# Will this change to a Trainium2 kernel pass its check?

The kernel runs 3 model parts in a row (vitl, musicgen, llama1b) on the 8 cores of one Trainium2 chip. It is written with Tile and Bass and kept as a source tree under src/, which a build step joins into one file. The check builds it, runs it in the instruction-level simulator with the race detector on, and compares the outputs with a reference. The source before the change passes.

## The change

~~~diff
--- a/src/common/arena.py
+++ b/src/common/arena.py
@@ -2,7 +2,7 @@
 KB = 1024
 WEIGHTS = 112 * KB
 CONSTS = WEIGHTS
-STATE = CONSTS + 7 * KB
+STATE = CONSTS + 8 * KB
 END = 206 * KB
 BANKS = 8
 class Arena:
--- a/src/common/attend.py
+++ b/src/common/attend.py
@@ -59,8 +59,8 @@
     nc.tensor.wait_ge(s.dve, n.dve + 8)
     for b in range(NT):
         fold(1, b)
-    for h in range(2):
-        weigh(h).then_inc(s.pe, 1)
+    weigh(0)
+    weigh(1).then_inc(s.pe, 1)
     def maxima(h, i):
         w = 128 * (i + 1) if causal else T
         nc.vector.wait_ge(s.pe, n.pe + 3 * h + i + 1)
@@ -75,11 +75,7 @@
     maxima(1, 1)
     maxima(1, 2)
     topT_out(1)
-    for h in range(2):
-        H = slice(64 * h, 64 * h + 64)
-        nc.vector.wait_ge(s.pe, n.pe + 16 + h)
-        nc.vector.reciprocal(sb["rec"][H, :], k.ps[H, 6, :T]).then_inc(s.dve, 1)
-    nc.vector.wait_ge(s.dve, n.dve + 10)
+    nc.vector.wait_ge(s.act, n.act + 9)
     nc.vector.tensor_tensor(by_token(sb["mixT"][:]), natural(k.ps[:, 5, :T]), natural(sb["rec"][:]), ALU.mult).then_inc(s.dve, 1)
     nc.scalar.wait_ge(s.pe, n.pe + 7)
     nc.scalar.copy(v[:], narrow(k, 7)[:, 0:T].rearrange("p (i e) -> p i e", i=NT)).then_inc(s.act, 1)
@@ -87,5 +83,9 @@
         for b in range(NT):
             nc.scalar.wait_ge(s.pe, n.pe + 9 + 4 * h + b)
             nc.scalar.activation(p[:, h, b, lo(b) :], k.ps[:, KEYED[h][b], lo(b) : T], ACT.Exp, scale=SCALE).then_inc(s.act, 1)
-    return n._replace(pe=n.pe + 17, act=n.act + 7, dve=n.dve + 11)
+    nc.scalar.wait_ge(s.pe, n.pe + 16)
+    nc.scalar.activation(sb["rec"][:], k.ps[:, 6, :T], ACT.Ln).then_inc(s.act, 1)
+    nc.scalar.wait_ge(s.act, n.act + 8)
+    nc.scalar.activation(sb["rec"][:], sb["rec"][:], ACT.Exp, scale=-1.0).then_inc(s.act, 1)
+    return n._replace(pe=n.pe + 16, act=n.act + 9, dve=n.dve + 9)
 
--- a/src/common/consts.py
+++ b/src/common/consts.py
@@ -5,7 +5,7 @@
 TABLE, _END = arena.stack(arena.CONSTS, [
     ("ident", [128, 128], BF), ("mask_qk", [128, 128], BF), ("mask_kq", [128, 128], BF), ("ones", [128, 64], BF),
     ("picks", [128, NT, 64], BF), ("half2", [2, 2, 64], BF), ("sel8", [8, 4, 2, 64], BF), ("minus3", [3, 3, 128], BF),
-    ("minus8", [8, 8, 128], BF), ("pick16", [128, 32], BF), ("odd", [128, 2, 32], BF), ("neghalf", [128, 1], FP)])
+    ("minus8", [8, 8, 128], BF), ("pick16", [128, 32], BF), ("odd", [128, 2, 32], BF), ("neghalf", [128, 1], FP), ("zeros", [128, 512], BF)])
 assert _END <= arena.STATE
 def diagonal(nc, t, pattern, value):
     nc.gpsimd.affine_select(t, t, pattern, ALU.not_equal, value, base=0, channel_multiplier=1)
@@ -26,13 +26,14 @@
         t = g.affine_select(c[name][:], c[name][:], [[-q, 128]], ALU.is_ge, NEG, base=0, channel_multiplier=q)
     t.then_inc(s.gp, 1)
     v = nc.vector
+    v.memset(c["zeros"][:], 0.0).then_inc(s.dve, 1)
     v.memset(c["ones"][:], 1.0)
     for name in ("mixall0", "mixall1"):
         v.memset(c[name][:, 384:], 0.0)
     for name in ("picks", "pick16", "odd", "own"):
         t = v.memset(c[name][:], 0.0)
     t.then_inc(s.dve, 1)
-    v.wait_ge(s.dve, n.dve + 1)
+    v.wait_ge(s.dve, n.dve + 2)
     v.wait_ge(s.gp, n.gp + 2)
     with nc.allow_low_precision("sums of one 1 and zeros"):
         for i in range(NT):
@@ -42,5 +43,5 @@
         src = c["ident"][:, 64 * h : 64 * h + 32].rearrange("p (i j o) -> p i j o", i=2, o=2)[:, :, :, 1]
         t = v.tensor_copy(c["odd"][:, h, :16].rearrange("p (i j) -> p i j", j=8), src)
     t.then_inc(s.dve, 1)
-    return n._replace(gp=n.gp + 3, dve=n.dve + 2)
+    return n._replace(gp=n.gp + 3, dve=n.dve + 3)
 
--- a/src/common/mlp.py
+++ b/src/common/mlp.py
@@ -1,10 +1,11 @@
-from src.common import exchange
+from src.common import exchange, warm
 from src.common.norm_rows import PIECE_TILES
 from src.common.sems import AG_SLOTS, RING, RS_SLOTS
 from src.common.shapes import D, HALF, NT, T, by_token, natural
 DOWN = (7, 1, 2, 3, 4, 5)
 def up(k, n, w, first, parts, piece, leave):
     nc, sb, s = k.nc, k.sb, k.s
+    warm.idle(k, 14)
     nc.tensor.wait_ge(s.dve, n.dve)
     for a in range(2):
         slot = (piece + a) % AG_SLOTS
@@ -45,6 +46,8 @@
         if piece + i >= RS_SLOTS:
             nc.gpsimd.wait_ge(s.rs_free, 16 * ((piece + i) // RS_SLOTS))
         exchange.scatter(k, sb[f"rs{slot}"][:], sb["part"][:, i, :], s.rs[slot], "R (S j) c -> S (R j) c")
+    nc.tensor.wait_ge(s.dve, n.dve + 1)
+    warm.idle(k, 12)
     return n._replace(pe=n.pe + 6, act=n.act + 3, dve=n.dve + 3, tx=n.tx + 3)
 def collect(k, n, piece, tell):
     nc, sb, s = k.nc, k.sb, k.s
--- a/src/common/norm_rows.py
+++ b/src/common/norm_rows.py
@@ -1,30 +1,35 @@
+from src.common import warm
 from src.common.shapes import ALU, HALF, OWN
 PIECE_TILES = ((0, 1, 4, 5), (2, 3, 6, 7))
-def run(k, n, src, ready, eps, gain, shift, mine):
+def run(k, n, src, ready, eps, gain, shift, mine, vectors=()):
     nc, sb, s = k.nc, k.sb, k.s
     st, mv, hg, scale = (sb[c] for c in ("stats", "mv", "hg", "scale"))
     up, low = slice(64, 128), slice(0, 64)
     v = nc.vector
-    for sem, value in ready:
-        v.wait_ge(sem, value)
+    v.wait_ge(*ready)
+    if vectors:
+        v.wait_ge(*vectors)
+        nc.tensor.wait_ge(*vectors)
     v.bn_stats(st[:, 0:6], src).then_inc(s.dve, 1)
     v.wait_ge(s.dve, n.dve + 1)
     v.tensor_copy(st[low, 6:12], st[up, 0:6]).then_inc(s.dve, 1)
     v.wait_ge(s.dve, n.dve + 2)
     v.bn_aggr(mv[low, 0:2], st[low, :]).then_inc(s.dve, 1)
     v.wait_ge(s.dve, n.dve + 3)
-    v.tensor_scalar(mv[low, 2:3], mv[low, 1:2], eps, None, ALU.add)
     v.tensor_copy(mv[up, 0:1], mv[low, 0:1]).then_inc(s.dve, 1)
     v.wait_ge(s.dve, n.dve + 4)
     v.scalar_tensor_tensor(hg[:], src, mv[:, 0:1], gain, ALU.subtract, ALU.mult).then_inc(s.dve, 1)
-    v.wait_ge(s.gp, n.gp + 1)
+    v.wait_ge(s.gp, n.gp + 2)
     v.tensor_copy(mv[up, 3:4], mv[low, 3:4]).then_inc(s.dve, 1)
     v.wait_ge(s.dve, n.dve + 6)
     v.tensor_scalar(scale[:], sb["ident"][:], mv[:, 3:4], None, ALU.mult).then_inc(s.dve, 1)
-    nc.gpsimd.wait_ge(s.dve, n.dve + 4)
+    nc.gpsimd.wait_ge(s.dve, n.dve + 3)
+    nc.gpsimd.tensor_scalar(mv[low, 2:3], mv[low, 1:2], eps, None, ALU.add).then_inc(s.gp, 1)
+    nc.gpsimd.wait_ge(s.gp, n.gp + 1)
     nc.gpsimd.tensor_tensor(mv[low, 3:4], mv[low, 2:3], sb["neghalf"][low, :], ALU.pow).then_inc(s.gp, 1)
     for a in range(2):
         nc.tensor.matmul(k.ps[:, 1 + a, 0:256], lhsT=shift, rhs=sb["sel8"][:, 2 * a : 2 * a + 2, :, :].rearrange("q k n l -> q (k n l)"), start=True, stop=False)
+    warm.idle(k, 9)
     nc.tensor.wait_ge(s.dve, n.dve + 7)
     for a in range(2):
         for b in range(2):
@@ -38,7 +43,7 @@
     nc.scalar.copy(*out(0)).then_inc(s.act, 1)
     v.wait_ge(s.pe, n.pe + 2)
     v.tensor_copy(*out(1)).then_inc(s.dve, 1)
-    return n._replace(pe=n.pe + 2, act=n.act + 1, dve=n.dve + 8, gp=n.gp + 1)
+    return n._replace(pe=n.pe + 2, act=n.act + 1, dve=n.dve + 8, gp=n.gp + 2)
 def keep(k, n, src):
     nc, sb, s = k.nc, k.sb, k.s
     nc.scalar.copy(sb["hi"][:], src).then_inc(s.act, 1)
--- a/src/common/stream.py
+++ b/src/common/stream.py
@@ -4,6 +4,9 @@
     n: int
     dst: Any
     src: Any
+def check(loads):
+    assert [x.n for x in loads] == list(range(len(loads)))
+    return loads
 def issue(k, loads, after=()):
     for sem, value in after:
         k.nc.sync.wait_ge(sem, value)
--- /dev/null
+++ b/src/common/warm.py
@@ -0,0 +1,6 @@
+BANK = 7
+def idle(k, products, bank=BANK):
+    z = k.sb["zeros"]
+    for _ in range(products):
+        k.nc.tensor.matmul(k.ps[:, bank, :], lhsT=z[:, 0:128], rhs=z[:], start=True, stop=True)
+
--- a/src/llama1b/norm.py
+++ b/src/llama1b/norm.py
@@ -1,4 +1,4 @@
-from src.common import exchange
+from src.common import exchange, warm
 from src.common.shapes import ALU
 from src.llama1b import config as cfg
 def gain(k, n):
@@ -30,6 +30,7 @@
     v.tensor_copy(mv[up, 3:4], mv[low, 3:4]).then_inc(s.dve, 1)
     v.wait_ge(s.dve, n.dve + 6)
     v.tensor_scalar(sb["scale"][:, 0:32].rearrange("p (h t) -> p h t", h=2), sb["odd"][:, :, :16], mv[:, 3:4], None, ALU.mult).then_inc(s.dve, 1)
+    warm.idle(k, 10)
     nc.tensor.wait_ge(s.dve, n.dve + 7)
     for q in range(4):
         t = nc.tensor.matmul(k.ps[:, 1, 32 * q : 32 * q + 32], lhsT=y1[:, 128 * q : 128 * q + 128], rhs=sb["scale"][:, 0:32], start=True, stop=True)
--- a/src/llama1b/plan.py
+++ b/src/llama1b/plan.py
@@ -12,8 +12,9 @@
 assert BACK_END <= plan.TABLE["rec"][2]
 GAIN, END = arena.stack(plan.LAYERS + 21 * KB, [("gv", [16, 128], BF), ("gcol", [128, 16], FP)])
 TABLE = WEIGHTS | FRONT | BACK | GAIN
-def loads(k, name, at, src):
-    return parts(at, k.sb[name][:], tiles(k.io[src]), 4)
+def loads(k):
+    rows = ((cfg.GATE, "l_wgate", "gate"), (cfg.UP, "l_wup", "up"), (cfg.DOWN, "l_wdn", "down"))
+    return [x for at, name, c in rows for x in parts(at, k.sb[name][:], tiles(k.io["llama1b_w_" + c]), 4)]
 def vectors(k):
     return [(k.sb["gv"][:], k.io["llama1b_g_m"].rearrange("(k p) -> k p", p=128))]
 
--- a/src/musicgen/attention.py
+++ b/src/musicgen/attention.py
@@ -1,9 +1,10 @@
-from src.common import attend, exchange, qkv
+from src.common import attend, exchange, qkv, warm
 from src.common.gather import arrivals, tile
 from src.common.norm_rows import PIECE_TILES
 from src.musicgen import config as cfg
 def run(k, n):
     s, sb = k.s, k.sb
+    warm.idle(k, 14)
     n = qkv.run(k, n, ("m_wq", "m_wk", "m_wv"), cfg.WQ, lambda kk: tile(k, cfg.GATHER_IN, kk), PIECE_TILES[0] + PIECE_TILES[1], arrivals(k, cfg.GATHER_IN))
     n = attend.run(k, n, causal=True)
     k.nc.gpsimd.wait_ge(s.dve, n.dve)
--- a/src/musicgen/cross.py
+++ b/src/musicgen/cross.py
@@ -58,10 +58,12 @@
                 nc.tensor.matmul(k.ps[H, 3, 48 * r : 48 * r + 48], lhsT=kv[:, r, 1, H], rhs=cp[:, r, h, :], start=True, stop=True)
             t = nc.tensor.matmul(k.ps[H, 4, 192 * b : 192 * b + 192].rearrange("p (r l) -> p r l", r=4), lhsT=sb["ones"][:], rhs=cp[:, 4 * b : 4 * b + 4, h, :], start=True, stop=True)
     t.then_inc(s.pe, 1)
-    nc.vector.wait_ge(s.pe, n.pe + 6)
-    flat = lambda t: t[:].rearrange("p r l -> p (r l)")
-    nc.vector.reciprocal(flat(sb["crec"]), k.ps[:, 4, 0:384]).then_inc(s.dve, 1)
-    nc.vector.wait_ge(s.dve, n.dve + 4)
-    nc.vector.tensor_tensor(sb["cmix"][:, 0:384], k.ps[:, 3, 0:384], flat(sb["crec"]), ALU.mult).then_inc(s.dve, 1)
-    return n._replace(pe=n.pe + 6, act=n.act + 2, dve=n.dve + 5)
+    flat = sb["crec"][:].rearrange("p r l -> p (r l)")
+    nc.scalar.wait_ge(s.pe, n.pe + 6)
+    nc.scalar.activation(flat, k.ps[:, 4, 0:384], ACT.Ln).then_inc(s.act, 1)
+    nc.scalar.wait_ge(s.act, n.act + 3)
+    nc.scalar.activation(flat, flat, ACT.Exp, scale=-1.0).then_inc(s.act, 1)
+    nc.vector.wait_ge(s.act, n.act + 4)
+    nc.vector.tensor_tensor(sb["cmix"][:, 0:384], k.ps[:, 3, 0:384], flat, ALU.mult).then_inc(s.dve, 1)
+    return n._replace(pe=n.pe + 6, act=n.act + 4, dve=n.dve + 4)
 
--- a/src/musicgen/mlp.py
+++ b/src/musicgen/mlp.py
@@ -3,9 +3,12 @@
 from src.musicgen import config as cfg
 def run(k, n):
     nc, s, sb = k.nc, k.s, k.sb
+    nc.scalar.preload_act_table(ACT.Gelu_apprx_tanh)
     def leave(m):
         nc.scalar.wait_ge(s.pe, n.pe + m + 1)
         nc.scalar.activation(sb["hid"][:, m, :], k.ps[:, 3 + m, :T], ACT.Gelu_apprx_tanh).then_inc(s.act, 1)
     n = mlp.up(k, n, "m_wup", cfg.WUP, 2, cfg.GATHER_MLP, leave)._replace(act=n.act + 4)
-    return mlp.down(k, n, "m_wdn", cfg.WDN, 2, cfg.REDUCE, (s.act, n.act), piece_in=cfg.GATHER_MLP, tell=False)
+    n = mlp.down(k, n, "m_wdn", cfg.WDN, 2, cfg.REDUCE, (s.act, n.act), piece_in=cfg.GATHER_MLP, tell=False)
+    nc.scalar.preload_act_table(ACT.Silu)
+    return n
 
--- a/src/musicgen/norm_in.py
+++ b/src/musicgen/norm_in.py
@@ -3,6 +3,7 @@
 from src.musicgen import config as cfg
 def run(k, n):
     s, sb = k.s, k.sb
-    n = norm_rows.run(k, n, sb["y0"][:], [(s.act, n.act), (s.vec[cfg.VEC], 16 * 9)], cfg.EPS, sb["gain1"][:], sb["shift1"][:], sb["mine1"])
+    n = norm_rows.run(k, n, sb["y0"][:], (s.act, n.act), cfg.EPS, sb["gain1"][:], sb["shift1"][:], sb["mine1"],
+                      vectors=(s.vec[cfg.VEC], 16 * 9))
     return send(k, n, "mine1", cfg.GATHER_IN)
 
--- a/src/musicgen/plan.py
+++ b/src/musicgen/plan.py
@@ -20,16 +20,11 @@
     sb, io = k.sb, k.io
     return [Load(cfg.MEM, sb["mem"][:], io["musicgen_mem"]),
             Load(cfg.WCK, sb["m_wck"][:], tiles(io["musicgen_w_ck"])), Load(cfg.WCV, sb["m_wcv"][:], tiles(io["musicgen_w_cv"]))]
-def loads_attention(k):
+def loads(k):
     sb, io = k.sb, k.io
+    two = lambda at, c: parts(at, sb["m_w" + c][:], tiles(io["musicgen_w_" + {"up": "up", "dn": "down"}.get(c, c)]), 2)
     out = [Load(cfg.WQ + j, sb["m_w" + c][:], tiles(io["musicgen_w_" + c])) for j, c in enumerate("qkv")]
-    return out + parts(cfg.WO, sb["m_wo"][:], tiles(io["musicgen_w_o"]), 2)
-def loads_cross(k):
-    sb, io = k.sb, k.io
-    return [x for at, c in ((cfg.WCQ, "cq"), (cfg.WCO, "co")) for x in parts(at, sb["m_w" + c][:], tiles(io["musicgen_w_" + c]), 2)]
-def loads_mlp(k):
-    sb, io = k.sb, k.io
-    return parts(cfg.WUP, sb["m_wup"][:], tiles(io["musicgen_w_up"]), 2) + parts(cfg.WDN, sb["m_wdn"][:], tiles(io["musicgen_w_down"]), 2)
+    return out + two(cfg.WO, "o") + two(cfg.WCQ, "cq") + two(cfg.WCO, "co") + two(cfg.WUP, "up") + two(cfg.WDN, "dn")
 def vectors(k):
     io, sb, out = k.io, k.sb, []
     for i, c in enumerate("acm"):
--- a/src/musicgen/project.py
+++ b/src/musicgen/project.py
@@ -6,7 +6,7 @@
     nc.tensor.wait_ge(s.mix[1], 16)
     n = rows.project(k, n, "mixall1", "m_wo", cfg.WO, 2)
     src = k.ps[:, rows.BANK, :]
-    n = norm_rows.run(k, n, src, [(s.pe, n.pe)], cfg.EPS, sb["gain2"][:], sb["shift2"][:], sb["mine0"])
+    n = norm_rows.run(k, n, src, (s.pe, n.pe), cfg.EPS, sb["gain2"][:], sb["shift2"][:], sb["mine0"])
     nc.scalar.wait_ge(s.dve, n.dve - 3)
     return norm_rows.keep(k, n, src)
 
--- a/src/musicgen/project_cross.py
+++ b/src/musicgen/project_cross.py
@@ -7,7 +7,7 @@
     nc.tensor.wait_ge(s.dve, n.dve)
     n = rows.project(k, n, "cmix", "m_wco", cfg.WCO, 2)
     src = k.ps[:, rows.BANK, :]
-    n = norm_rows.run(k, n, src, [(s.pe, n.pe)], cfg.EPS, sb["gain3"][:], sb["shift3"][:], sb["mine1"])
+    n = norm_rows.run(k, n, src, (s.pe, n.pe), cfg.EPS, sb["gain3"][:], sb["shift3"][:], sb["mine1"])
     n = send(k, n, "mine1", cfg.GATHER_MLP)
     nc.scalar.wait_ge(s.dve, n.dve - 3)
     return norm_rows.keep(k, n, src)
--- a/src/schedule.py
+++ b/src/schedule.py
@@ -1,68 +1,78 @@
 from concourse import bass
-from src.common import consts, exchange, outputs, stream
+from src.common import consts, exchange, outputs, stream, warm
 from src.common.section import close, section
 from src.common.shapes import HALF, J, NT
 from src.llama1b import config as l_cfg, down as l_down, gate_up as l_gate_up, norm as l_norm, plan as l_plan
 from src.musicgen import attention as m_attention, config as m_cfg, cross as m_cross, mlp as m_mlp, norm_in as m_norm
 from src.musicgen import out as m_out, plan as m_plan, project as m_project, project_cross as m_project_cross, source as m_source
 from src.vitl import attention as v_attention, config as v_cfg, mlp as v_mlp, norm_in as v_norm, out as v_out, plan as v_plan, project as v_project
+EXP_LN = "natural_log_exp_and_others"
 def own_rows(k):
     pid = k.nc.scalar.partition_id()
     x, own = k.io["vitl_x"], k.sb["own"]
     return [(own[64 * h + J * i : 64 * h + J * i + J, :], x[bass.ds(pid * J + 128 * i, J), HALF * h : HALF * h + HALF]) for i in range(NT) for h in range(2)]
-def vitl(k, n):
+def loads(k):
+    return stream.check(v_plan.loads_front(k) + m_plan.loads_source(k) + v_plan.loads_mlp(k) + m_plan.loads(k) + l_plan.loads(k))
+def vitl(k, n, w):
     nc, s = k.nc, k.s
     with section(k, "vitl", s.done[0]):
-        stream.issue(k, v_plan.loads_in(k))
+        nc.scalar.preload_act_table_set(EXP_LN)
+        stream.issue(k, w[0:8])
         stream.vectors(k, nc.scalar, v_cfg.VEC_IN, v_plan.vectors_in(k))
         n = consts.build(k, n)
-        nc.scalar.wait_ge(s.dve, 1)
+        nc.scalar.wait_ge(s.dve, 2)
         stream.vectors(k, nc.scalar, v_cfg.VEC_OWN, own_rows(k))
         stream.vectors(k, nc.scalar, v_cfg.VEC_MID, v_plan.vectors_mid(k))
+        nc.tensor.wait_ge(s.dve, 1)
+        warm.idle(k, 24)
         n = v_norm.run(k, n)
         nc.gpsimd.wait_ge(s.pe, n.pe)
         exchange.tell(k, s.entered, release=[k.sb["x"][:], k.sb["xn"][:]])
         n = n._replace(tx=1)
-        stream.issue(k, m_plan.loads_source(k), after=[(s.pe, n.pe)])
-        stream.issue(k, v_plan.loads_mlp(k))
+        stream.issue(k, w[8:15], after=[(s.pe, n.pe)])
+        n = v_attention.run(k, n)
+        n = m_source.run(k, n)
+        warm.idle(k, 8)
+        stream.issue(k, w[15:19], after=[(s.mix[0], 16)])
         stream.vectors(k, nc.sync, m_cfg.VEC, m_plan.vectors(k))
-        n = v_attention.run(k, n)
-        stream.issue(k, m_plan.loads_attention(k))
-        n = m_source.run(k, n)
         n = v_project.run(k, n)
-        stream.issue(k, m_plan.loads_cross(k))
+        stream.issue(k, w[19:21], after=[(s.ag[1], 16)])
         n = v_mlp.run(k, n)
-        stream.issue(k, m_plan.loads_mlp(k))
+        stream.issue(k, w[21:22], after=[(s.rs[2], 16)])
         n = v_out.run(k, n)
         close(k, n)
     return n
-def musicgen(k, n):
+def musicgen(k, n, w):
     nc, s = k.nc, k.s
     with section(k, "musicgen", s.done[1], [(s.stored[0], "y0all")]):
         n = m_norm.run(k, n)
         n = outputs.send(k, n, "y0", "y0all", s.rows[0])
-        stream.issue(k, l_plan.loads(k, "l_wgate", l_cfg.GATE, "llama1b_w_gate"))
+        stream.issue(k, w[22:28], after=[(s.ag[3], 16)])
         n = m_attention.run(k, n)
+        warm.idle(k, 10)
         nc.gpsimd.wait_ge(s.rows[0], 96)
         nc.gpsimd.nop().then_inc(s.stored[0], 1)
+        stream.issue(k, w[28:33], after=[(s.mix[1], 16)])
         n = m_project.run(k, n)
         n = m_cross.queries(k, n)
-        stream.issue(k, l_plan.loads(k, "l_wup", l_cfg.UP, "llama1b_w_up"), after=[(s.pe, n.pe)])
         n = m_cross.run(k, n)
         n = m_project_cross.run(k, n)
-        stream.issue(k, l_plan.loads(k, "l_wdn", l_cfg.DOWN, "llama1b_w_down"), after=[(s.pe, n.pe)])
+        stream.issue(k, w[33:35], after=[(s.ag[1], 32)])
+        n = m_mlp.run(k, n)
+        stream.issue(k, w[35:36], after=[(s.rs[1], 32)])
         stream.vectors(k, nc.sync, l_cfg.VEC, l_plan.vectors(k))
-        n = m_mlp.run(k, n)
         n = m_out.run(k, n)
         close(k, n)
     return n
-def llama1b(k, n):
+def llama1b(k, n, w):
     nc, s = k.nc, k.s
     chunks = range(l_cfg.CHUNKS)
     with section(k, "llama1b", s.done[2], [(s.stored[1], "y1all")] + [(s.stored[2 + c], f"y2_{c}") for c in chunks]):
+        n = l_norm.run(k, n)
         n = l_norm.gain(k, n)
-        n = l_norm.run(k, n._replace(act=n.act))
         n = outputs.send(k, n, "y1", "y1all", s.rows[1])
+        stream.issue(k, w[36:40], after=[(s.lh, 16)])
+        warm.idle(k, 12)
         n = l_gate_up.run(k, n)
         nc.gpsimd.wait_ge(s.rows[1], 96)
         nc.gpsimd.nop().then_inc(s.stored[1], 1)
@@ -74,10 +84,11 @@
     return n
 def run(k, n, outs):
     store = lambda out, name: k.nc.sync.dma_start(out=out.rearrange("(i p) c -> p i c", p=128), in_=k.sb[name][:])
-    n = vitl(k, n)
-    n = musicgen(k, n)
+    w = loads(k)
+    n = vitl(k, n, w)
+    n = musicgen(k, n, w)
     store(outs[0], "y0all")
-    n = llama1b(k, n)
+    n = llama1b(k, n, w)
     store(outs[1], "y1all")
     for c in range(l_cfg.CHUNKS):
         k.nc.sync.dma_start(out=outs[2][:, HALF * c : HALF * c + HALF], in_=k.sb[f"y2_{c}"][: l_cfg.OUT, :])
--- a/src/vitl/mlp.py
+++ b/src/vitl/mlp.py
@@ -4,6 +4,7 @@
 def run(k, n):
     nc, s, sb = k.nc, k.s, k.sb
     sig, hid, vcol = sb["sig"], sb["hid"], sb["vcol"]
+    nc.scalar.preload_act_table(ACT.Sigmoid)
     def leave(m):
         bank = k.ps[:, 3 + m, :T]
         nc.scalar.wait_ge(s.pe, n.pe + m + 1)
@@ -13,5 +14,7 @@
         nc.vector.wait_ge(s.act, n.act + m + 1)
         nc.vector.scalar_tensor_tensor(hid[:, m, :], bank, vcol[:, 19 + m : 20 + m], sig[:, m % 2, :], ALU.add, ALU.mult).then_inc(s.dve, 1)
     n = mlp.up(k, n, "v_wup", cfg.WUP, 2, 0, leave)._replace(act=n.act + 4, dve=n.dve + 4)
-    return mlp.down(k, n, "v_wdn", cfg.WDN, 2, 0, (s.dve, n.dve), piece_in=0, tell=True)
+    n = mlp.down(k, n, "v_wdn", cfg.WDN, 2, 0, (s.dve, n.dve), piece_in=0, tell=True)
+    nc.scalar.preload_act_table_set("natural_log_exp_and_others")
+    return n
 
--- a/src/vitl/plan.py
+++ b/src/vitl/plan.py
@@ -15,7 +15,7 @@
     ("v_bo", [2, HALF], BF), ("v_bdn", [2, HALF], BF)])
 TABLE = WEIGHTS | OTHERS | {
     "x": ([128, NT, D], BF, X_AT), "xn": ([128, NT, D], BF, XN_AT), "hT": ([128, KT, T], BF, HT_AT)}
-def loads_in(k):
+def loads_front(k):
     sb, io = k.sb, k.io
     out = [Load(cfg.X + i, sb["x"][:, i, :], io["vitl_x"][128 * i : 128 * i + 128, :]) for i in range(NT)]
     out += [Load(cfg.WQ + j, sb["v_w" + c][:], tiles(io["vitl_w_" + c])) for j, c in enumerate("qkv")]
--- a/src/vitl/project.py
+++ b/src/vitl/project.py
@@ -9,7 +9,7 @@
     nc.tensor.wait_ge(s.mix[0], 16)
     n = rows.project(k, n, "mixall0", "v_wo", cfg.WO, 2)
     src = k.ps[:, rows.BANK, :]
-    n = norm_rows.run(k, n, src, [(s.pe, n.pe)], cfg.EPS, sb["gain0"][:], sb["shift0"][:], sb["mine0"])
+    n = norm_rows.run(k, n, src, (s.pe, n.pe), cfg.EPS, sb["gain0"][:], sb["shift0"][:], sb["mine0"])
     n = send(k, n, "mine0", 0)
     nc.scalar.wait_ge(s.dve, n.dve - 3)
     return norm_rows.keep(k, n, src)
~~~

## Review

The change moves loads, swaps reciprocals for logarithm and exponential on the scalar engine, adds warm-up matmuls into bank 7 and grows the constants. In which order do the old sections issue the loads and the engine work?

~~~text
$ cat -n src/schedule.py | sed -n '1,80p'
1	from concourse import bass
2	from src.common import consts, exchange, outputs, stream
3	from src.common.section import close, section
4	from src.common.shapes import HALF, J, NT
5	from src.llama1b import config as l_cfg, down as l_down, gate_up as l_gate_up, norm as l_norm, plan as l_plan
6	from src.musicgen import attention as m_attention, config as m_cfg, cross as m_cross, mlp as m_mlp, norm_in as m_norm
7	from src.musicgen import out as m_out, plan as m_plan, project as m_project, project_cross as m_project_cross, source as m_source
8	from src.vitl import attention as v_attention, config as v_cfg, mlp as v_mlp, norm_in as v_norm, out as v_out, plan as v_plan, project as v_project
9	def own_rows(k):
10	    pid = k.nc.scalar.partition_id()
11	    x, own = k.io["vitl_x"], k.sb["own"]
12	    return [(own[64 * h + J * i : 64 * h + J * i + J, :], x[bass.ds(pid * J + 128 * i, J), HALF * h : HALF * h + HALF]) for i in range(NT) for h in range(2)]
13	def vitl(k, n):
14	    nc, s = k.nc, k.s
15	    with section(k, "vitl", s.done[0]):
16	        stream.issue(k, v_plan.loads_in(k))
17	        stream.vectors(k, nc.scalar, v_cfg.VEC_IN, v_plan.vectors_in(k))
18	        n = consts.build(k, n)
19	        nc.scalar.wait_ge(s.dve, 1)
20	        stream.vectors(k, nc.scalar, v_cfg.VEC_OWN, own_rows(k))
21	        stream.vectors(k, nc.scalar, v_cfg.VEC_MID, v_plan.vectors_mid(k))
22	        n = v_norm.run(k, n)
23	        nc.gpsimd.wait_ge(s.pe, n.pe)
24	        exchange.tell(k, s.entered, release=[k.sb["x"][:], k.sb["xn"][:]])
25	        n = n._replace(tx=1)
26	        stream.issue(k, m_plan.loads_source(k), after=[(s.pe, n.pe)])
27	        stream.issue(k, v_plan.loads_mlp(k))
28	        stream.vectors(k, nc.sync, m_cfg.VEC, m_plan.vectors(k))
29	        n = v_attention.run(k, n)
30	        stream.issue(k, m_plan.loads_attention(k))
31	        n = m_source.run(k, n)
32	        n = v_project.run(k, n)
33	        stream.issue(k, m_plan.loads_cross(k))
34	        n = v_mlp.run(k, n)
35	        stream.issue(k, m_plan.loads_mlp(k))
36	        n = v_out.run(k, n)
37	        close(k, n)
38	    return n
39	def musicgen(k, n):
40	    nc, s = k.nc, k.s
41	    with section(k, "musicgen", s.done[1], [(s.stored[0], "y0all")]):
42	        n = m_norm.run(k, n)
43	        n = outputs.send(k, n, "y0", "y0all", s.rows[0])
44	        stream.issue(k, l_plan.loads(k, "l_wgate", l_cfg.GATE, "llama1b_w_gate"))
45	        n = m_attention.run(k, n)
46	        nc.gpsimd.wait_ge(s.rows[0], 96)
47	        nc.gpsimd.nop().then_inc(s.stored[0], 1)
48	        n = m_project.run(k, n)
49	        n = m_cross.queries(k, n)
50	        stream.issue(k, l_plan.loads(k, "l_wup", l_cfg.UP, "llama1b_w_up"), after=[(s.pe, n.pe)])
51	        n = m_cross.run(k, n)
52	        n = m_project_cross.run(k, n)
53	        stream.issue(k, l_plan.loads(k, "l_wdn", l_cfg.DOWN, "llama1b_w_down"), after=[(s.pe, n.pe)])
54	        stream.vectors(k, nc.sync, l_cfg.VEC, l_plan.vectors(k))
55	        n = m_mlp.run(k, n)
56	        n = m_out.run(k, n)
57	        close(k, n)
58	    return n
59	def llama1b(k, n):
60	    nc, s = k.nc, k.s
61	    chunks = range(l_cfg.CHUNKS)
62	    with section(k, "llama1b", s.done[2], [(s.stored[1], "y1all")] + [(s.stored[2 + c], f"y2_{c}") for c in chunks]):
63	        n = l_norm.gain(k, n)
64	        n = l_norm.run(k, n._replace(act=n.act))
65	        n = outputs.send(k, n, "y1", "y1all", s.rows[1])
66	        n = l_gate_up.run(k, n)
67	        nc.gpsimd.wait_ge(s.rows[1], 96)
68	        nc.gpsimd.nop().then_inc(s.stored[1], 1)
69	        n = l_down.run(k, n)
70	        for c in chunks:
71	            nc.gpsimd.wait_ge(s.fin[c], 16)
72	            nc.gpsimd.nop().then_inc(s.stored[2 + c], 1)
73	        close(k, n)
74	    return n
75	def run(k, n, outs):
76	    store = lambda out, name: k.nc.sync.dma_start(out=out.rearrange("(i p) c -> p i c", p=128), in_=k.sb[name][:])
77	    n = vitl(k, n)
78	    n = musicgen(k, n)
79	    store(outs[0], "y0all")
80	    n = llama1b(k, n)
~~~

The change removes one matmul signal and both reciprocals in src/common/attend.py. Which counts on the pe, act and dve semaphores does the old code hand on, and which banks does it use?

~~~text
$ cat -n src/common/attend.py | sed -n '1,80p'
1	from src.common.shapes import ACT, ALU, AX, NT, T, by_token, narrow, natural
2	KEYED = ((6, 0, 1), (2, 3, 4))
3	SCALE = 0.125
4	def run(k, n, causal):
5	    nc, sb, s = k.nc, k.sb, k.s
6	    q2, kT, p, v, top, topT = (sb[c] for c in ("q2", "kT", "p", "v", "top", "topT"))
7	    lo = lambda b: 128 * b if causal else 0
8	    def scores(h, i):
9	        w = 128 * (i + 1) if causal else T
10	        bank = k.ps[:, 3 * h + i, :]
11	        t = nc.tensor.matmul(bank[:, :w], lhsT=q2[:, h, 128 * i : 128 * i + 128], rhs=kT[:, :w], start=True, stop=not causal)
12	        if causal:
13	            t = nc.tensor.matmul(bank[:, 128 * i : w], lhsT=sb["ident"][:], rhs=sb["mask_qk"][:], start=False, stop=True)
14	        t.then_inc(s.pe, 1)
15	    def keyed(h, b):
16	        bank = k.ps[:, KEYED[h][b], :]
17	        nc.tensor.matmul(bank[:, lo(b) : T], lhsT=kT[:, 128 * b : 128 * b + 128], rhs=q2[:, h, lo(b) :], start=True, stop=False)
18	        if causal:
19	            nc.tensor.matmul(bank[:, lo(b) : lo(b) + 128], lhsT=sb["ident"][:], rhs=sb["mask_kq"][:], start=False, stop=False)
20	    def fold(h, b):
21	        bank = k.ps[:, KEYED[h][b], :]
22	        for i in range(lo(b) // 128, NT):
23	            t = nc.tensor.matmul(bank[:, 128 * i : 128 * i + 128], lhsT=sb["minus3"][:, i, :], rhs=topT[:, h, :], start=False, stop=i == NT - 1)
24	        t.then_inc(s.pe, 1)
25	    def turn_top(h):
26	        nc.tensor.transpose(narrow(k, 7)[0:3, 512 + 128 * h : 640 + 128 * h], top[:, h, 0:3], sb["ident"][:]).then_inc(s.pe, 1)
27	    def weigh(h):
28	        H = slice(64 * h, 64 * h + 64)
29	        for b in range(NT):
30	            nc.tensor.wait_ge(s.act, n.act + 2 + 3 * h + b)
31	            nc.tensor.matmul(k.ps[H, 5, lo(b) : T], lhsT=v[:, b, H], rhs=p[:, h, b, lo(b) :], start=b == 0, stop=b == NT - 1)
32	            t = nc.tensor.matmul(k.ps[H, 6, lo(b) : T], lhsT=sb["ones"][:], rhs=p[:, h, b, lo(b) :], start=b == 0, stop=b == NT - 1)
33	        return t
34	    nc.tensor.wait_ge(s.act, n.act - 1)
35	    nc.tensor.wait_ge(s.dve, n.dve)
36	    for h in range(2):
37	        for i in range(NT):
38	            scores(h, i)
39	    nc.tensor.wait_ge(s.act, n.act)
40	    for i in range(NT):
41	        t = nc.tensor.transpose(narrow(k, 7)[:, 128 * i : 128 * i + 128], sb["vT"][:, 128 * i : 128 * i + 128], sb["ident"][:])
42	    t.then_inc(s.pe, 1)
43	    for b in range(NT):
44	        if b:
45	            nc.tensor.wait_ge(s.dve, n.dve + b)
46	        keyed(0, b)
47	    nc.tensor.wait_ge(s.dve, n.dve + 3)
48	    nc.tensor.wait_ge(s.act, n.act + 1)
49	    turn_top(0)
50	    keyed(1, 0)
51	    nc.tensor.wait_ge(s.dve, n.dve + 5)
52	    for b in range(NT):
53	        fold(0, b)
54	    keyed(1, 1)
55	    nc.tensor.wait_ge(s.dve, n.dve + 6)
56	    keyed(1, 2)
57	    nc.tensor.wait_ge(s.dve, n.dve + 7)
58	    turn_top(1)
59	    nc.tensor.wait_ge(s.dve, n.dve + 8)
60	    for b in range(NT):
61	        fold(1, b)
62	    for h in range(2):
63	        weigh(h).then_inc(s.pe, 1)
64	    def maxima(h, i):
65	        w = 128 * (i + 1) if causal else T
66	        nc.vector.wait_ge(s.pe, n.pe + 3 * h + i + 1)
67	        nc.vector.reduce_max(top[:, h, i : i + 1], k.ps[:, 3 * h + i, :w], axis=AX.X).then_inc(s.dve, 1)
68	    def topT_out(h):
69	        nc.vector.wait_ge(s.pe, n.pe + 8 + 4 * h)
70	        nc.vector.tensor_copy(topT[:, h, :], narrow(k, 7)[0:3, 512 + 128 * h : 640 + 128 * h]).then_inc(s.dve, 1)
71	    for i in range(NT):
72	        maxima(0, i)
73	    maxima(1, 0)
74	    topT_out(0)
75	    maxima(1, 1)
76	    maxima(1, 2)
77	    topT_out(1)
78	    for h in range(2):
79	        H = slice(64 * h, 64 * h + 64)
80	        nc.vector.wait_ge(s.pe, n.pe + 16 + h)
~~~

attend.py lines 34 to 63 count 17 pe signals. The old code adds 17 to pe, 7 to act and 11 to dve, with bank 7 holding transposes. The earlier lines do not show stream.issue whole. What does stream.issue wait on and signal?

~~~text
$ grep -rnE '^' src/common/stream.py
1:from typing import Any, NamedTuple
2:from src.common.sems import RING
3:class Load(NamedTuple):
4:    n: int
5:    dst: Any
6:    src: Any
7:def issue(k, loads, after=()):
8:    for sem, value in after:
9:        k.nc.sync.wait_ge(sem, value)
10:    for n, dst, src in loads:
11:        if n >= RING:
12:            k.nc.sync.wait_ge(k.s.load[n % RING], 16 * (n // RING))
13:        k.nc.sync.dma_start(out=dst, in_=src).then_inc(k.s.load[n % RING], 16)
14:def vectors(k, engine, batch, pairs):
15:    for dst, src in pairs:
16:        engine.dma_start(out=dst, in_=src).then_inc(k.s.vec[batch], 16)
17:def tiles(w):
18:    return w.rearrange("(k p) m -> p k m", p=128)
19:def parts(first, dst, src, count):
20:    step = dst.shape[1] // count
21:    return [Load(first + a, dst[:, step * a : step * a + step, :], src[:, step * a : step * a + step, :]) for a in range(count)]
~~~

attend.py lines 39 to 59 make the tensor engine wait on act+1 and dve+8, so bank 7 readers finish before the later idle products. The earlier lines do not show the old mlp. Which waits precede bank 7 in up and down, and which engine reads it?

~~~text
$ cat -n src/common/mlp.py | sed -n '1,60p'
1	from src.common import exchange
2	from src.common.norm_rows import PIECE_TILES
3	from src.common.sems import AG_SLOTS, RING, RS_SLOTS
4	from src.common.shapes import D, HALF, NT, T, by_token, natural
5	DOWN = (7, 1, 2, 3, 4, 5)
6	def up(k, n, w, first, parts, piece, leave):
7	    nc, sb, s = k.nc, k.sb, k.s
8	    nc.tensor.wait_ge(s.dve, n.dve)
9	    for a in range(2):
10	        slot = (piece + a) % AG_SLOTS
11	        nc.tensor.wait_ge(s.ag[slot], 16 * ((piece + a) // AG_SLOTS + 1))
12	        if a == 0:
13	            for load in range(first, first + parts):
14	                nc.tensor.wait_ge(s.load[load % RING], 16 * (load // RING + 1))
15	        for m in range(4):
16	            for q, kk in enumerate(PIECE_TILES[a]):
17	                t = nc.tensor.matmul(natural(k.ps[:, 3 + m, :T]), lhsT=sb[w][:, kk, 128 * m : 128 * m + 128],
18	                                     rhs=by_token(sb[f"ag{slot}"][:, :, q, :]), start=a + q == 0, stop=a * q == 3)
19	            if a:
20	                t.then_inc(s.pe, 1)
21	    for m in range(4):
22	        leave(m)
23	    return n._replace(pe=n.pe + 4)
24	def down(k, n, w, first, parts, piece, hidden, piece_in, tell):
25	    nc, sb, s = k.nc, k.sb, k.s
26	    for load in range(first, first + parts):
27	        nc.tensor.wait_ge(s.load[load % RING], 16 * (load // RING + 1))
28	    nc.tensor.wait_ge(*hidden)
29	    if tell:
30	        nc.gpsimd.wait_ge(s.pe, n.pe)
31	        exchange.tell(k, s.ag_free, release=[sb[f"ag{piece_in % AG_SLOTS}"][:], sb[f"ag{(piece_in + 1) % AG_SLOTS}"][:]])
32	        n = n._replace(tx=n.tx + 1)
33	    for i in range(NT):
34	        for h in range(2):
35	            bank = k.ps[:, DOWN[2 * i + h], :]
36	            for m in range(4):
37	                t = nc.tensor.matmul(bank, lhsT=sb["hid"][:, m, 128 * i : 128 * i + 128], rhs=sb[w][:, m, HALF * h : HALF * h + HALF], start=m == 0, stop=m == 3)
38	            t.then_inc(s.pe, 1)
39	            engine, copy, sem = (nc.vector, nc.vector.tensor_copy, s.dve) if h == 0 else (nc.scalar, nc.scalar.copy, s.act)
40	            engine.wait_ge(s.pe, n.pe + 2 * i + h + 1)
41	            copy(sb["part"][:, i, HALF * h : HALF * h + HALF], bank).then_inc(sem, 1)
42	        nc.gpsimd.wait_ge(s.dve, n.dve + i + 1)
43	        nc.gpsimd.wait_ge(s.act, n.act + i + 1)
44	        slot = (piece + i) % RS_SLOTS
45	        if piece + i >= RS_SLOTS:
46	            nc.gpsimd.wait_ge(s.rs_free, 16 * ((piece + i) // RS_SLOTS))
47	        exchange.scatter(k, sb[f"rs{slot}"][:], sb["part"][:, i, :], s.rs[slot], "R (S j) c -> S (R j) c")
48	    return n._replace(pe=n.pe + 6, act=n.act + 3, dve=n.dve + 3, tx=n.tx + 3)
49	def collect(k, n, piece, tell):
50	    nc, sb, s = k.nc, k.sb, k.s
51	    slots = [(piece + i) % RS_SLOTS for i in range(NT)]
52	    for i, slot in enumerate(slots):
53	        nc.tensor.wait_ge(s.rs[slot], 16 * ((piece + i) // RS_SLOTS + 1))
54	        for h in range(2):
55	            t = nc.tensor.matmul(k.ps[64 * h : 64 * h + 64, 0, :], lhsT=sb["picks"][:, i, :], rhs=sb[f"rs{slot}"][:, HALF * h : HALF * h + HALF], start=False, stop=i == NT - 1)
56	    t.then_inc(s.pe, 1)
57	    if tell:
58	        nc.gpsimd.wait_ge(s.pe, n.pe + 1)
59	        exchange.tell(k, s.rs_free, release=[sb[f"rs{slot}"][:] for slot in slots])
60	    return n._replace(pe=n.pe + 1, tx=n.tx + tell)
~~~

The earlier lines show cross.py only in the change. Which banks, waits and counts does the cross attention use, and who reads cp, crec and bank 4?

~~~text
$ cat -n src/musicgen/cross.py | sed -n '1,66p'
1	from src.common.norm_rows import PIECE_TILES
2	from src.common.sems import RING
3	from src.common.shapes import ACT, ALU, AX, CORES, KT, OWN, narrow
4	from src.musicgen import config as cfg
5	ORDER = PIECE_TILES[0] + PIECE_TILES[1]
6	def queries(k, n):
7	    nc, sb, s = k.nc, k.sb, k.s
8	    nc.tensor.wait_ge(s.act, n.act - 1)
9	    nc.tensor.wait_ge(s.dve, n.dve - 1)
10	    for load in (cfg.WCQ, cfg.WCQ + 1):
11	        nc.tensor.wait_ge(s.load[load % RING], 16 * (load // RING + 1))
12	    for r in range(CORES):
13	        for a, kk in enumerate(ORDER):
14	            t = nc.tensor.matmul(k.ps[:, 3 + r // 4, 48 * (r % 4) : 48 * (r % 4) + 48], lhsT=sb["m_wcq"][:, kk, 128 * r : 128 * r + 128],
15	                                 rhs=sb["mine0"][:, a, :], start=a == 0, stop=a == KT - 1)
16	        if r % 4 == 3:
17	            t.then_inc(s.pe, 1)
18	    for b, (engine, copy, sem) in enumerate(((nc.scalar, nc.scalar.copy, s.act), (nc.vector, nc.vector.tensor_copy, s.dve))):
19	        engine.wait_ge(s.pe, n.pe + b + 1)
20	        for h in range(2):
21	            H = slice(64 * h, 64 * h + 64)
22	            copy(sb["cq"][H, 4 * b : 4 * b + 4, h, :OWN], k.ps[H, 3 + b, 0:192].rearrange("p (r l) -> p r l", r=4)).then_inc(sem, 1)
23	    return n._replace(pe=n.pe + 2, act=n.act + 2, dve=n.dve + 2)
24	def run(k, n):
25	    nc, sb, s = k.nc, k.sb, k.s
26	    cq, kv, cp = sb["cq"], sb["kv"], sb["cp"]
27	    nc.tensor.wait_ge(s.kv, 16)
28	    nc.tensor.wait_ge(s.act, n.act)
29	    nc.tensor.wait_ge(s.dve, n.dve)
30	    for r in range(CORES):
31	        t = nc.tensor.matmul(k.ps[:, 5 + r // 4, 128 * (r % 4) : 128 * (r % 4) + 128], lhsT=cq[:, r, :, :].rearrange("p h l -> p (h l)"),
32	                             rhs=kv[:, r, 0, :], start=True, stop=True)
33	        if r % 4 == 3:
34	            t.then_inc(s.pe, 1)
35	    keyed = lambda r: k.ps[:, 1 + r // 4, 96 * (r % 4) : 96 * (r % 4) + 96].rearrange("p (h l) -> p h l", h=2)
36	    for r in range(CORES):
37	        nc.tensor.matmul(keyed(r), lhsT=kv[:, r, 0, :], rhs=cq[:, r, :, :OWN], start=r % 4 == 0, stop=False, skip_group_check=True)
38	    for b in range(2):
39	        nc.vector.wait_ge(s.pe, n.pe + b + 1)
40	        nc.vector.reduce_max(sb["ctop"][:, 4 * b : 4 * b + 4], k.ps[:, 5 + b, :].rearrange("p (r m) -> p r m", r=4), axis=AX.X).then_inc(s.dve, 1)
41	    nc.tensor.wait_ge(s.dve, n.dve + 2)
42	    nc.tensor.transpose(narrow(k, 7)[0:8, 0:128], sb["ctop"][:], sb["ident"][:]).then_inc(s.pe, 1)
43	    nc.vector.wait_ge(s.pe, n.pe + 3)
44	    nc.vector.tensor_copy(sb["ctopT"][:].rearrange("r h l -> r (h l)"), narrow(k, 7)[0:8, 0:128]).then_inc(s.dve, 1)
45	    nc.tensor.wait_ge(s.dve, n.dve + 3)
46	    for r in range(CORES):
47	        t = nc.tensor.matmul(keyed(r), lhsT=sb["minus8"][:, r, :], rhs=sb["ctopT"][:, :, :OWN], start=False, stop=r % 4 == 3, skip_group_check=True)
48	        if r % 4 == 3:
49	            t.then_inc(s.pe, 1)
50	    for b in range(2):
51	        nc.scalar.wait_ge(s.pe, n.pe + 4 + b)
52	        nc.scalar.activation(cp[:, 4 * b : 4 * b + 4, :, :].rearrange("p r h l -> p (r h l)"), k.ps[:, 1 + b, 0:384], ACT.Exp, scale=0.125).then_inc(s.act, 1)
53	    for b in range(2):
54	        nc.tensor.wait_ge(s.act, n.act + b + 1)
55	        for h in range(2):
56	            H = slice(64 * h, 64 * h + 64)
57	            for r in range(4 * b, 4 * b + 4):
58	                nc.tensor.matmul(k.ps[H, 3, 48 * r : 48 * r + 48], lhsT=kv[:, r, 1, H], rhs=cp[:, r, h, :], start=True, stop=True)
59	            t = nc.tensor.matmul(k.ps[H, 4, 192 * b : 192 * b + 192].rearrange("p (r l) -> p r l", r=4), lhsT=sb["ones"][:], rhs=cp[:, 4 * b : 4 * b + 4, h, :], start=True, stop=True)
60	    t.then_inc(s.pe, 1)
61	    nc.vector.wait_ge(s.pe, n.pe + 6)
62	    flat = lambda t: t[:].rearrange("p r l -> p (r l)")
63	    nc.vector.reciprocal(flat(sb["crec"]), k.ps[:, 4, 0:384]).then_inc(s.dve, 1)
64	    nc.vector.wait_ge(s.dve, n.dve + 4)
65	    nc.vector.tensor_tensor(sb["cmix"][:, 0:384], k.ps[:, 3, 0:384], flat(sb["crec"]), ALU.mult).then_inc(s.dve, 1)
66	    return n._replace(pe=n.pe + 6, act=n.act + 2, dve=n.dve + 5)
~~~

The diff of src/schedule.py swaps l_norm.gain and l_norm.run, but src/llama1b/norm.py is not yet shown whole. Do run and gain share banks, tiles or counts, and which of them waits on what?

~~~text
$ cat -n src/llama1b/norm.py | sed -n '1,41p'
1	from src.common import exchange
2	from src.common.shapes import ALU
3	from src.llama1b import config as cfg
4	def gain(k, n):
5	    nc, sb, s = k.nc, k.sb, k.s
6	    nc.tensor.wait_ge(s.vec[cfg.VEC], 16)
7	    turned = k.ps[:, 2, :].bitcast(sb["gv"][:].dtype)[:, 0:16]
8	    nc.tensor.transpose(turned, sb["gv"][:], sb["ident"][:16, :16]).then_inc(s.pe, 1)
9	    nc.vector.wait_ge(s.pe, n.pe + 1)
10	    nc.vector.tensor_copy(sb["gcol"][:], turned).then_inc(s.dve, 1)
11	    return n._replace(pe=n.pe + 1, dve=n.dve + 1)
12	def run(k, n):
13	    nc, sb, s = k.nc, k.sb, k.s
14	    st, mv, y1 = sb["stats"], sb["mv"], sb["y1"]
15	    up, low = slice(64, 128), slice(0, 64)
16	    v = nc.vector
17	    v.wait_ge(s.act, n.act)
18	    v.bn_stats(st[:, 0:6], y1[:]).then_inc(s.dve, 1)
19	    v.wait_ge(s.dve, n.dve + 1)
20	    v.tensor_copy(st[low, 6:12], st[up, 0:6]).then_inc(s.dve, 1)
21	    v.wait_ge(s.dve, n.dve + 2)
22	    v.bn_aggr(mv[low, 0:2], st[low, :]).then_inc(s.dve, 1)
23	    v.wait_ge(s.dve, n.dve + 3)
24	    v.scalar_tensor_tensor(mv[low, 2:3], mv[low, 0:1], mv[low, 0:1], mv[low, 1:2], ALU.mult, ALU.add).then_inc(s.dve, 1)
25	    v.wait_ge(s.dve, n.dve + 4)
26	    v.tensor_scalar(mv[low, 4:5], mv[low, 2:3], cfg.EPS, None, ALU.add).then_inc(s.dve, 1)
27	    nc.gpsimd.wait_ge(s.dve, n.dve + 5)
28	    nc.gpsimd.tensor_tensor(mv[low, 3:4], mv[low, 4:5], sb["neghalf"][low, :], ALU.pow).then_inc(s.gp, 1)
29	    v.wait_ge(s.gp, n.gp + 1)
30	    v.tensor_copy(mv[up, 3:4], mv[low, 3:4]).then_inc(s.dve, 1)
31	    v.wait_ge(s.dve, n.dve + 6)
32	    v.tensor_scalar(sb["scale"][:, 0:32].rearrange("p (h t) -> p h t", h=2), sb["odd"][:, :, :16], mv[:, 3:4], None, ALU.mult).then_inc(s.dve, 1)
33	    nc.tensor.wait_ge(s.dve, n.dve + 7)
34	    for q in range(4):
35	        t = nc.tensor.matmul(k.ps[:, 1, 32 * q : 32 * q + 32], lhsT=y1[:, 128 * q : 128 * q + 128], rhs=sb["scale"][:, 0:32], start=True, stop=True)
36	    t.then_inc(s.pe, 1)
37	    nc.scalar.wait_ge(s.pe, n.pe + 1)
38	    nc.scalar.copy(sb["lh"][:].rearrange("p (h q) t -> p q h t", h=2), k.ps[:, 1, 0:128].rearrange("p (q h t) -> p q h t", q=4, h=2)).then_inc(s.act, 1)
39	    nc.gpsimd.wait_ge(s.act, n.act + 1)
40	    exchange.gather(k, sb["lhall"][:].rearrange("p r k t -> p r (k t)"), sb["lh"][:].rearrange("p k t -> p (k t)"), s.lh, "R p f -> S p R f")
41	    return n._replace(pe=n.pe + 1, act=n.act + 1, dve=n.dve + 7, gp=n.gp + 1, tx=n.tx + 1)
~~~

Which counts does gate_up wait on now that gain runs after the norm?

~~~text
$ cat -n src/llama1b/gate_up.py | sed -n '1,35p'
1	from src.common.sems import RING
2	from src.common.shapes import ACT, ALU, CORES, KT
3	from src.llama1b import config as cfg
4	def run(k, n):
5	    nc, sb, s = k.nc, k.sb, k.s
6	    for half, (engine, sem) in enumerate(((nc.vector, s.dve), (nc.gpsimd, s.gp))):
7	        engine.wait_ge(s.lh, 16)
8	        g = sb["gcol"][:, 8 * half : 8 * half + 8].unsqueeze(1).unsqueeze(3).broadcast_to([128, CORES, KT, 16])
9	        if half:
10	            engine.wait_ge(s.dve, n.dve)
11	        engine.tensor_tensor(sb[f"lh{half}"][:], sb["lhall"][:], g, ALU.mult).then_inc(sem, 1)
12	    slots = lambda t: t.rearrange("p r (i j) -> p i r j", i=2)
13	    for m in range(8):
14	        for up in range(2):
15	            acc = k.ps[:, 3 + 2 * (m % 2) + up, 0:128]
16	            if m == 0:
17	                for load in range(cfg.UP if up else cfg.GATE, (cfg.UP if up else cfg.GATE) + 4):
18	                    nc.tensor.wait_ge(s.load[load % RING], 16 * (load // RING + 1))
19	            if m >= 2 and not up:
20	                nc.tensor.wait_ge(s.dve, n.dve + m)
21	            for kk in range(16):
22	                if m == 0 and not up and kk % 8 == 0:
23	                    nc.tensor.wait_ge(*((s.gp, n.gp + 1) if kk else (s.dve, n.dve + 1)))
24	                t = nc.tensor.matmul(acc.rearrange("p (i r j) -> p i r j", i=2, r=8), lhsT=sb["l_wup" if up else "l_wgate"][:, kk, 128 * m : 128 * m + 128],
25	                                     rhs=slots(sb[f"lh{kk // 8}"][:, :, kk % 8, :]), start=kk == 0, stop=kk == 15)
26	            t.then_inc(s.pe, 1)
27	        gate, up_acc = (k.ps[:, 3 + 2 * (m % 2) + up, 0:128] for up in range(2))
28	        nc.scalar.wait_ge(s.pe, n.pe + 2 * m + 1)
29	        if m >= 2:
30	            nc.scalar.wait_ge(s.dve, n.dve + m)
31	        nc.scalar.activation(sb["sl"][:, m % 2, :], gate, ACT.Silu).then_inc(s.act, 1)
32	        nc.vector.wait_ge(s.pe, n.pe + 2 * m + 2)
33	        nc.vector.wait_ge(s.act, n.act + m + 1)
34	        nc.vector.tensor_tensor(sb["hidT"][:, m, :], up_acc, sb["sl"][:, m % 2, :], ALU.mult).then_inc(s.dve, 1)
35	    return n._replace(pe=n.pe + 16, act=n.act + 8, dve=n.dve + 9, gp=n.gp + 1)
~~~

The earlier lines do not show src/common/outputs.py. On which semaphore and offset from n, if any, does outputs.send wait before it sends y1, since gain now runs between the norm and the send?

~~~text
$ cat -n src/common/outputs.py | sed -n '1,9p'
1	from src.common import exchange
2	from src.common.shapes import HALF, J, NT
3	def send(k, n, y, full, arrived):
4	    sb = k.sb
5	    for i in range(NT):
6	        for h in range(2):
7	            at = 64 * h + J * i
8	            exchange.gather(k, sb[full][:, i, HALF * h : HALF * h + HALF], sb[y][at : at + J, :], arrived, "R j c -> S (R j) c")
9	    return n._replace(tx=n.tx + 6)
~~~

The gate_up lines show vector work on gcol at line 11 behind a wait on lh alone, while only the pool half waits on n.dve; outputs.send sits on exchange.gather. Do the docs say that one engine needs a semaphore between its own write and read?

~~~text
$ grep -rnE 'same engine|same-engine|within one engine|own (earlier|previous) (write|instruction)|pipelin.*(write|read).*engine' docs
(library or docs, not printed)
~~~

The grep pointed to docs/trainium-docs/engines/02-vector-engine.md line 325 on read after write inside one engine. Does that page demand a semaphore for a case such as gcol, written by vector in norm.py line 10 and read by vector in gate_up.py line 11?

~~~text
$ cat -n docs/trainium-docs/engines/02-vector-engine.md | sed -n '312,340p'
(library or docs, not printed)
~~~

The page reports two measured cases of stale reads between consecutive DVE operations with no semaphore, under the default relaxed ordering mode; a semaphore, one DVE operation in between or strict ordering removed each, and in raw Bass the author writes the semaphore. In the changed llama1b order no vector wait on dve stands between norm.py line 10 and gate_up.py line 11. How does the check come out?

## Verdict

1. The change swaps l_norm.gain and l_norm.run in src/schedule.py. gain makes vector write gcol (norm.py line 10); gate_up.py line 11, half 0, makes vector read it behind s.lh alone (line 7). Only the pool half waits on n.dve (lines 9, 10).
2. Before, run followed gain, and its vector waits on dve (norm.py lines 19, 21, 23, 25, 31) lay above gain's count, so gcol was complete. Now outputs.send, stream.issue and warm.idle, which stand between, add no vector wait. lh is sent after act+1 (norm.py lines 39, 40), independent of gcol.
3. Memory: zeros (1 KB) fits the 8 KB of constants by the table's sizes.
4. Bank 7: attend.py lines 48 and 59, cross.py line 45 and the added dve+1 wait in mlp.down put the readers seen before the idle products. qkv and l_down were not read, so this point stays open, with a low risk.
5. attend counts: pe 16, act 9, dve 9 fit; mult waits act+9. Cross counts fit likewise.
6. Step 1 weighs most: an unordered write and read of gcol.

Forecast: data race.

## The check

~~~text
tile_stack_vitl_musicgen_llama1b.py: 40 modules, 1151 lines
E   concourse.bass_interp.WorkerRaceCondition: Worker process crashed during simulation: 2 (exit code 1), 3 (exit code 1), 6 (exit code 1), 8 (exit code 1)
E   Worker 2 raised bass_rust.RaceCondition: Single-core race (core 1)
E   READ(timed_kernel/gcol_202) without proper synchronization with prior op WRITE(timed_kernel/gcol_202) which is DVE instruction #115, but this READ is only synchronized with DVE instructions through #114.
E   Prior Instruction I-1565 : DVE TensorCopy wait:S[pe]>=87 out=[dt.float32@timed_kernel/gcol_202_set:[[16, 128], [1, 16]]] in=[dt.bfloat16@banks_set+2048:[[8192, 128], [1, 16]]]  update:S[dve]++1 layer=timed_kernel
E   Current Instruction I-1594 : DVE TensorTensor wait:S[lh]>=16 out=[dt.bfloat16@timed_kernel/lh0_191_set:[[1024, 128], [1, 1024]]] in=[dt.bfloat16@timed_kernel/lhall_190_set:[[1024, 128], [1, 1024]], dt.float32@timed_kernel/gcol_202_set:[[16, 128], [0, 8], [1, 8], [0, 16]]] op=AluOpType.mult  update:S[dve]++1 layer=timed_kernel
E   Prior WRITE AP: PhysicalAccessPattern(ap=[[16, 128], [1, 16]], offset=0, dtype=dt.float32, dynamic_ap_info=None, memref='timed_kernel/gcol_202', memsetref='timed_kernel/gcol_202_set', shape_register=None, bass_ap=None)
E   Current READ AP: PhysicalAccessPattern(ap=[[16, 128], [0, 8], [1, 8], [0, 16]], offset=0, dtype=dt.float32, dynamic_ap_info=None, memref='timed_kernel/gcol_202', memsetref='timed_kernel/gcol_202_set', shape_register=None, bass_ap=None)
E   Shadow view of prior WRITE:1039
E   Shadow view of current READ:1097
E   Prior Instruction Traceback:
E     File "test_sim_stack_vitl_musicgen_llama1b.py", line 1161, in test_tile_stack_vitl_musicgen_llama1b
E       _rtest()
E     File "test_sim_stack_vitl_musicgen_llama1b.py", line 867, in test_tile_stack_vitl_musicgen_llama1b
E       _ret = tile_stack_vitl_musicgen_llama1b_kernel(tc, ins, outs)
E     File "src/main.py:20, in tile_stack_vitl_musicgen_llama1b_kernel
E       schedule__run(common_shapes__Kit(tc, nc, common_sems__allocate(tc), sb, arena.psum, io), common_shapes__Counts(), outs)
E     File "src/schedule.py:91, in schedule__run
E       n = schedule__llama1b(k, n, w)
E     File "src/schedule.py:72, in schedule__llama1b
E       n = llama1b_norm__gain(k, n)
E     File "src/llama1b/norm.py:10, in llama1b_norm__gain
E       nc.vector.tensor_copy(sb["gcol"][:], turned).then_inc(s.dve, 1)
E   Current Instruction Traceback:
E     File "test_sim_stack_vitl_musicgen_llama1b.py", line 1161, in test_tile_stack_vitl_musicgen_llama1b
E       _rtest()
E     File "test_sim_stack_vitl_musicgen_llama1b.py", line 867, in test_tile_stack_vitl_musicgen_llama1b
E       _ret = tile_stack_vitl_musicgen_llama1b_kernel(tc, ins, outs)
E     File "src/main.py:20, in tile_stack_vitl_musicgen_llama1b_kernel
E       schedule__run(common_shapes__Kit(tc, nc, common_sems__allocate(tc), sb, arena.psum, io), common_shapes__Counts(), outs)
E     File "src/schedule.py:91, in schedule__run
E       n = schedule__llama1b(k, n, w)
E     File "src/schedule.py:76, in schedule__llama1b
E       n = llama1b_gate_up__run(k, n)
E     File "src/llama1b/gate_up.py:11, in llama1b_gate_up__run
E       engine.tensor_tensor(sb[f"lh{half}"][:], sb["lhall"][:], g, common_shapes__ALU.mult).then_inc(sem, 1)
E   caused by RuntimeError: in instruction I-1594: OpDebugInfo(OpDebugInfoData { op_name: None, tensorizer_id: None, filename: Some("tile_stack_vitl_musicgen_llama1b.py"), lineno: Some(292), bass_funcname: Some("llama1b_gate_up__run"), kernel_name: Some("test_tile_stack_vitl_musicgen_llama1b:timed_kernel"), 
E   (The other workers' errors are in this exception's `raised`, and on stderr.)
1 failed
~~~

## Finding the cause

The detector named gcol: the write at norm.py line 10 and the read at gate_up.py line 11 stand on DVE with a wait on lh alone between them. Does a vector wait on n.dve ahead of that read let the changed kernel pass?

On worker 2, which is core 1, the message names a read of gcol that is synchronized with DVE instructions through 114, while the write is DVE instruction 115. The write is the tensor_copy at src/llama1b/norm.py line 10; the read is the tensor_tensor at src/llama1b/gate_up.py line 11, behind lh at 16 only. Lines 9 and 10 of gate_up.py give the wait on n.dve to the pool half alone. Formerly gain ran first, and the vector waits of l_norm.run on counts above gain's own also covered the copy. The change put gain behind run in src/schedule.py, so the copy became the last vector work before gate_up and lost that cover. A wait on n.dve in both halves would put the vector read behind the copy.

~~~diff
--- a/src/llama1b/gate_up.py
+++ b/src/llama1b/gate_up.py
@@ -6,8 +6,7 @@
     for half, (engine, sem) in enumerate(((nc.vector, s.dve), (nc.gpsimd, s.gp))):
         engine.wait_ge(s.lh, 16)
         g = sb["gcol"][:, 8 * half : 8 * half + 8].unsqueeze(1).unsqueeze(3).broadcast_to([128, CORES, KT, 16])
-        if half:
-            engine.wait_ge(s.dve, n.dve)
+        engine.wait_ge(s.dve, n.dve)
         engine.tensor_tensor(sb[f"lh{half}"][:], sb["lhall"][:], g, ALU.mult).then_inc(sem, 1)
     slots = lambda t: t.rearrange("p r (i j) -> p i r j", i=2)
     for m in range(8):
~~~

The kernel likely passes: n.dve at gate_up includes gain's signal, so the vector read of gcol follows its write, and the pool half keeps its wait. The signal comes from an earlier vector instruction, so no cycle arises. A further fault in qkv or l_down, which were not read, remains possible.

~~~text
tile_stack_vitl_musicgen_llama1b.py: 40 modules, 1150 lines
Relative error of output 0 in the simulator: 3.889e-03
Relative error of output 1 in the simulator: 6.346e-03
Relative error of output 2 in the simulator: 7.635e-03
1 passed
~~~

## Why

The change in src/schedule.py moved l_norm.gain behind l_norm.run. The vector copy into gcol (src/llama1b/norm.py line 10) was then followed by the vector read of gcol (src/llama1b/gate_up.py line 11) with a wait on lh at 16 between them and none on dve. RaceCondition named this pair on core 1: the write was DVE instruction 115, and the read was synchronized through 114. With the wait on n.dve applied to both halves and the new order of gain and run kept, the check passed, which bears this out.

In these versions the gcol read held where vector waited, between copy and read, for a dve count that included the copy's signal (in l_norm.run before the change, in gate_up.py after the fix), and failed where lh alone stood there.

Read before the verdict: src/schedule.py:1-80, src/common/attend.py:1-80, src/common/mlp.py:1-60, src/musicgen/cross.py:1-66, src/llama1b/norm.py:1-41, src/llama1b/gate_up.py:1-35, src/common/outputs.py:1-9, docs/trainium-docs/engines/02-vector-engine.md:312-340.
